# Will this change to a Trainium2 kernel pass its check?

The kernel runs 3 model parts in a row (aimv2, helium, llama1b) on the 8 cores of one Trainium2 chip. It is written with Tile and Bass and kept as a source tree under src/, which a build step joins into one file. The check builds it, runs it in the instruction-level simulator with the race detector on, and compares the outputs with a reference. The source before the change passes.

## The change

~~~diff
--- a/src/common/arena.py
+++ b/src/common/arena.py
@@ -20,12 +20,12 @@
     rows=(0, 1, 2, 3), q=4, k=5, v=6, table=7,
     scores=(0, 1, 2, 3), weights=(4, 7), mix=(5, 6), project=(7, 1, 2, 3),
     gate=(4, 4, 6, 4), up=(5, 5, 7, 5), hidden=(0, 1), down=((6, 7), (2, 3), (2, 3), (2, 3)),
-    fold=(2, 6, 2, 0), out=(2, 3, 0, 3),
+    fold=(2, 6, 2, 0), out=(2, 3, 3, 3),
 )
 HELIUM = SimpleNamespace(
     norm=(1, 0), raw=(6, 6, 4), swapped=(7, 7, 5), scores=((6, 7), (6, 7), (4, 5)), weights=(0, 1), project=(2, 6, 7),
 )
-LLAMA1B = SimpleNamespace(chain=3, qkv=2, past=2, values=2, keys=(2, 3, 4, 5))
+LLAMA1B = SimpleNamespace(chain=3, qkv=2, past=2, values=2, keys=(6, 7, 4, 5))
 class Arena:
     def __init__(self, nc, stack):
         self.nc = nc
--- a/src/helium/loads.py
+++ b/src/helium/loads.py
@@ -13,8 +13,7 @@
     k.stream.load("load_angles", loads)
 def load_front(k, b, after):
     low, high = rows(k, b, 0), rows(k, b, 1)
-    k.stream.load("load_helium", low[:1] + high, after=after)
-    k.stream.load("load_helium_kv", low[1:], queue="scalar", after=after)
+    k.stream.load("load_helium", [low[0], low[1], high[0], low[2], high[1], high[2]], after=after)
 def load_back(k, b, after):
     src = k.ins["helium_w_o"][:, :].rearrange("(k p) c -> p k c", p=P)
     k.stream.load("load_helium_o", pieces(b.wo, b.wo[:], src, 8), after=after)
--- a/src/llama1b/plan.py
+++ b/src/llama1b/plan.py
@@ -4,8 +4,8 @@
 from src.llama1b.config import HEAD, HEADS, KT, OUT, PAIRS, PAST, QUARTERS, ROWS, SEQS, TILES
 CACHE = {
     **per(2, "kc", [P, SEQS // 2, TILES, HEAD], BF16),
+    "keysT": ([P, PAIRS, PAST], BF16),
     "vc": ([P, SEQS, TILES, HEAD], BF16),
-    "keysT": ([P, PAIRS, PAST], BF16),
 }
 FRONT_A = {"wq": ([P, KT, HEADS * HEAD], BF16)}
 FRONT_B = {"wkv": ([P, CORES, 2, 2, HEAD], BF16)}
--- a/src/schedule.py
+++ b/src/schedule.py
@@ -96,23 +96,21 @@
         (turn, a, 3), (rotate, b, 0), (own, a, b, 0), (warm, 4, 3),
         (scores, b, 0, 0), (scores, b, 0, 1), (fold, a, 2), (send_z, a, 2), (warm, 4, 3), (divide, b, 0, 0), (weights, b, 0, 0, dve), (warm, 4, 1),
         (divide, b, 0, 1), (weights, b, 0, 1, dve), (warm, 4, 1), *mix(0),
-        (down, a, 3, dve, act), (send_down, a, 3), (a_up.squares, a, 0, act), (up, a, 0, 0), (a_fold.rows, a, 1),
-        (sq, a, b, 1, dve), (products, a, b, 1, 0), (sums, b, 1), (roots, b, 1), (products, a, b, 1, 1), (rounded, b, 1), (values, b, 1),
-        (a_up.sums, a, 0), (a_up.roots, a, 0),
+        (down, a, 3, dve, act), (send_down, a, 3), (a_up.squares, a, 0, act), (up, a, 0, 0), keys[0], (a_up.sums, a, 0), (a_up.roots, a, 0),
+        (up, a, 0, 1), (a_up.activate, a, 0), keys[1], (a_fold.rows, a, 1), (turn, a, 0), (warm, 3, 1),
         (h_project.run, b, 0), (l_loads.load_front, c, [b.mixR[0]]), (l_loads.load_cache, c, "k", [1], [b.mixR[0]]),
-        (swap, b, 1), (l_enter.pick, b, c), (l_enter.send, c), (table, b, 1), (rotate, b, 1), (own, a, b, 1),
-        (scores, b, 1, 0), (scores, b, 1, 1), keys[0], (fold, a, 3), (send_z, a, 3), keys[1], (up, a, 0, 1), (a_fold.rows, a, 2),
-        (l_enter.gain, c), (l_loads.load_cache, c, "v", [0, 1], [c.xR]), (l_loads.load_back, c, [c.xR]),
-        (divide, b, 1, 0), (divide, b, 1, 1), (l_qkv.products, c, 0), (l_enter.sums, c), (l_enter.roots, c), (a_up.activate, a, 0),
-        (l_qkv.tables, c), (l_qkv.scale_tables, c), (l_qkv.products, c, 1),
-        (l_qkv.rotate, c), (weights, b, 1, 0, act), (weights, b, 1, 1, act), keys[2], keys[3],
-        (l_scores.spread, c), *mix(1), (turn, a, 0), (a_fold.rows, a, 3), (outputs.send_first, a, b), (l_scores.scores, c), (sq, a, b, 2, dve),
+        (sq, a, b, 1, dve), (l_enter.pick, b, c), (l_enter.send, c), (products, a, b, 1, 0), (sums, b, 1), (roots, b, 1), (products, a, b, 1, 1),
+        (rounded, b, 1), (values, b, 1), (fold, a, 3), (send_z, a, 3), (swap, b, 1), (table, b, 1), keys[2], (a_fold.rows, a, 2),
+        (l_enter.gain, c), (l_loads.load_cache, c, "v", [0, 1], [c.xR]), (l_loads.load_back, c, [c.xR]), (rotate, b, 1), (own, a, b, 1),
+        (l_qkv.products, c, 0), (l_enter.sums, c), (l_enter.roots, c), (l_qkv.tables, c), (l_qkv.scale_tables, c), (l_qkv.products, c, 1),
+        (l_qkv.rotate, c), keys[3], (scores, b, 1, 0), (scores, b, 1, 1),
+        (l_scores.spread, c), (a_fold.rows, a, 3), (outputs.send_first, a, b), (warm, 2, 2), (l_scores.scores, c), (sq, a, b, 2, dve),
         (l_scores.exponents, c), (products, a, b, 2, 0), (sums, b, 2), (roots, b, 2), (products, a, b, 2, 1), (l_scores.divide, c), (rounded, b, 2),
         (l_mix.turn, c), (table, b, 2), (swap, b, 2), (values, b, 2),
-        (l_mix.values, c), (rotate, b, 2), (own, a, b, 2), (warm, 6, 2), (l_mix.lift, c), (l_mix.send, c),
-        (scores, b, 2, 0), (scores, b, 2, 1), (down, a, 0, dve, act), (send_down, a, 0), (divide, b, 2, 0), (divide, b, 2, 1),
-        (weights, b, 2, 0, dve), (weights, b, 2, 1, act), *mix(2), (outputs.store_first, a, b), (l_project.run, b, c), (h_project.run, b, 1), (fold, a, 0),
-        (a_fold.rows, a, 0), (warm, 3, 2), (h_project.run, b, 2),
+        (l_mix.values, c), (rotate, b, 2), (own, a, b, 2), (divide, b, 1, 0), (divide, b, 1, 1), (warm, 6, 2), (l_mix.lift, c), (l_mix.send, c),
+        (scores, b, 2, 0), (scores, b, 2, 1), (weights, b, 1, 0, dve), (weights, b, 1, 1, act), *mix(1), (divide, b, 2, 0), (divide, b, 2, 1),
+        (down, a, 0, dve, act), (send_down, a, 0), (weights, b, 2, 0, dve), (weights, b, 2, 1, act), *mix(2), (outputs.store_first, a, b),
+        (l_project.run, b, c), (h_project.run, b, 1), (fold, a, 0), (a_fold.rows, a, 0), (warm, 3, 2), (h_project.run, b, 2),
         (outputs.send_last, a, b, c), (outputs.store_last, a, b, c),
     ]
 
~~~

## Review

The diff reorders the last part of the list in src/schedule.py, moves keysT before vc in src/llama1b/plan.py and changes bank numbers in src/common/arena.py. The schedule hunk comes first: what do keys, mix and the surrounding entries stand for, and in what order do the entries run before the change?

~~~text
$ cat -n src/schedule.py | sed -n '50,118p'
50	        (gains.turn, 7, 1), CUT,
51	        (turn, a, 1), (copy, a, 1, dve), (squares, a, 1), (turn, a, 2), (copy, a, 2, dve), (squares, a, 2),
52	        (turn, a, 3), (copy, a, 3, dve), (squares, a, 3), (warm, 7, 1), (a_norm.roots, a), (l_loads.load_cache, c, "k", [0], []),
53	        (a_loads.load_own, a),
54	        (consts.rest,), (h_weights.constants, b), CUT,
55	    ]
56	def aimv2(k, a, b, c):
57	    act, dve = k.act, k.dve
58	    scores, exponents, weights, copy, mix, send_mix = a_att.scores, a_att.exponents, a_att.weights, a_att.copy, a_att.mix, a_att.send
59	    project, send_x1 = a_project.run, a_project.send
60	    gain = lambda lane, w, tiles: (a_up.gains, a, lane, w, tiles)
61	    scale = lambda lane, half, tiles: (h_weights.scale, b, lane, half, tiles)
62	    sq, up, sums, roots = a_up.squares, a_up.products, a_up.sums, a_up.roots
63	    activate, turn, down, send_down = a_up.activate, a_up.turn, a_down.run, a_down.send
64	    queries, keys, values = a_qkv.copy_queries, a_qkv.copy_keys, a_qkv.copy_values
65	    return [
66	        (a_qkv.gains_qk, a), (a_qkv.gains_v, a), (a_norm.diagonals, a), (a_qkv.products_qk, a),
67	        (a_qkv.products_v, a, range(6)), (queries, a, 1, 1), (keys, a), (queries, a, 2, 2),
68	        (scores, a, 1), (a_qkv.products_v, a, (6, 7)), (scores, a, 2), (scores, a, 3), (exponents, a, 1), (values, a),
69	        (queries, a, 0, 1), (scores, a, 0), (exponents, a, 2),
70	        (warm, 4, 2), (weights, a, 1), (exponents, a, 3), (warm, 5, 2), (copy, a, 1, dve), (mix, a, 1), (send_mix, a, 1),
71	        (weights, a, 2), (warm, 6, 1), (copy, a, 2, act), (exponents, a, 0), (mix, a, 2), (send_mix, a, 2),
72	        (weights, a, 3), (warm, 5, 2), (copy, a, 3, dve), (mix, a, 3), (send_mix, a, 3),
73	        (gains.turn, 4, 2), (weights, a, 0), (warm, 6, 1), (copy, a, 0, act), (warm, 4, 3),
74	        (project, a, 1), (send_x1, a, 1), gain(dve, a.wg, range(3)), (mix, a, 0),
75	        (project, a, 2), (send_x1, a, 2), (send_mix, a, 0), gain(dve, a.wg, range(3, 8)), gain(act, a.wu, range(2)),
76	        (project, a, 3), (send_x1, a, 3), gain(dve, a.wu, range(4, 8)), gain(act, a.wu, range(2, 4)), (warm, 4, 6),
77	        (sq, a, 1, dve), (h_loads.load_front, b, [a.x1R[1]]),
78	        (up, a, 1, 0), (sums, a, 1), (roots, a, 1), (up, a, 1, 1), (activate, a, 1),
79	        (up, a, 2, 0), (sq, a, 2, dve), (turn, a, 1), (h_weights.twice, b), (sums, a, 2), (roots, a, 2), (warm, 2, 1),
80	        (down, a, 1, dve, act), (send_down, a, 1),
81	        (up, a, 2, 1), scale(dve, 0, range(5)), (activate, a, 2), (sq, a, 3, act), (up, a, 3, 0), scale(dve, 0, (5, 6, 7)),
82	        (sums, a, 3), (roots, a, 3), (turn, a, 2), scale(act, 1, (0,)), (project, a, 0), scale(dve, 1, (5, 6, 7)), (warm, 2, 3),
83	        (a_fold.run, a, 1), (a_fold.send, a, 1), (send_x1, a, 0), scale(act, 1, (1, 2, 3)), (down, a, 2, act, act), (send_down, a, 2), scale(act, 1, (4,)),
84	        (h_weights.add_up, b, (0, 1, 2, 3, 5, 6, 7, 4)), (up, a, 3, 1), (h_weights.angles, b, (7, 6)), (activate, a, 3), (warm, 7, 1),
85	    ]
86	def helium(k, a, b, c):
87	    act, dve = k.act, k.dve
88	    scores, divide, weights, keys = h_att.scores, h_att.divide, h_att.weights, l_cache.steps(k, c)
89	    up, turn, down, send_down, fold, send_z = a_up.products, a_up.turn, a_down.run, a_down.send, a_fold.run, a_fold.send
90	    sq, products, sums, roots, rounded = h_norm.squares, h_qkv.products, h_norm.sums, h_norm.roots, h_qkv.rounded
91	    swap, values, table, rotate, own = h_qkv.swap, h_qkv.values, h_norm.table, h_qkv.rotate, h_project.own_columns
92	    mix = lambda t: [(h_att.mix, b, t, 0), (h_att.mix, b, t, 1), (h_att.send, b, t)]
93	    return [
94	        (sq, a, b, 0, act), (h_loads.load_back, b, [a.zR[0]]), (l_loads.load_queries, c, [a.zR[0]]),
95	        (products, a, b, 0, 0), (sums, b, 0), (roots, b, 0), (products, a, b, 0, 1), (rounded, b, 0), (values, b, 0), (swap, b, 0), (table, b, 0),
96	        (turn, a, 3), (rotate, b, 0), (own, a, b, 0), (warm, 4, 3),
97	        (scores, b, 0, 0), (scores, b, 0, 1), (fold, a, 2), (send_z, a, 2), (warm, 4, 3), (divide, b, 0, 0), (weights, b, 0, 0, dve), (warm, 4, 1),
98	        (divide, b, 0, 1), (weights, b, 0, 1, dve), (warm, 4, 1), *mix(0),
99	        (down, a, 3, dve, act), (send_down, a, 3), (a_up.squares, a, 0, act), (up, a, 0, 0), (a_fold.rows, a, 1),
100	        (sq, a, b, 1, dve), (products, a, b, 1, 0), (sums, b, 1), (roots, b, 1), (products, a, b, 1, 1), (rounded, b, 1), (values, b, 1),
101	        (a_up.sums, a, 0), (a_up.roots, a, 0),
102	        (h_project.run, b, 0), (l_loads.load_front, c, [b.mixR[0]]), (l_loads.load_cache, c, "k", [1], [b.mixR[0]]),
103	        (swap, b, 1), (l_enter.pick, b, c), (l_enter.send, c), (table, b, 1), (rotate, b, 1), (own, a, b, 1),
104	        (scores, b, 1, 0), (scores, b, 1, 1), keys[0], (fold, a, 3), (send_z, a, 3), keys[1], (up, a, 0, 1), (a_fold.rows, a, 2),
105	        (l_enter.gain, c), (l_loads.load_cache, c, "v", [0, 1], [c.xR]), (l_loads.load_back, c, [c.xR]),
106	        (divide, b, 1, 0), (divide, b, 1, 1), (l_qkv.products, c, 0), (l_enter.sums, c), (l_enter.roots, c), (a_up.activate, a, 0),
107	        (l_qkv.tables, c), (l_qkv.scale_tables, c), (l_qkv.products, c, 1),
108	        (l_qkv.rotate, c), (weights, b, 1, 0, act), (weights, b, 1, 1, act), keys[2], keys[3],
109	        (l_scores.spread, c), *mix(1), (turn, a, 0), (a_fold.rows, a, 3), (outputs.send_first, a, b), (l_scores.scores, c), (sq, a, b, 2, dve),
110	        (l_scores.exponents, c), (products, a, b, 2, 0), (sums, b, 2), (roots, b, 2), (products, a, b, 2, 1), (l_scores.divide, c), (rounded, b, 2),
111	        (l_mix.turn, c), (table, b, 2), (swap, b, 2), (values, b, 2),
112	        (l_mix.values, c), (rotate, b, 2), (own, a, b, 2), (warm, 6, 2), (l_mix.lift, c), (l_mix.send, c),
113	        (scores, b, 2, 0), (scores, b, 2, 1), (down, a, 0, dve, act), (send_down, a, 0), (divide, b, 2, 0), (divide, b, 2, 1),
114	        (weights, b, 2, 0, dve), (weights, b, 2, 1, act), *mix(2), (outputs.store_first, a, b), (l_project.run, b, c), (h_project.run, b, 1), (fold, a, 0),
115	        (a_fold.rows, a, 0), (warm, 3, 2), (h_project.run, b, 2),
116	        (outputs.send_last, a, b, c), (outputs.store_last, a, b, c),
117	    ]
~~~

The old list finishes divide and weights for token tile 1 before values(b,2) at line 111; the new list runs products, rounded, swap, values, rotate and own for tile 2 first. The entries scores, divide, weights and mix come from h_att, imported in this file as helium attention, likely src/helium/attention.py. Which tiles and banks do they read and write, and are those kept per tile index?

~~~text
$ cat -n src/helium/attention.py | sed -n '1,70p'
1	from src.common import attention
2	from src.common.arena import HELIUM
3	from src.common.types import P
4	from src.helium.config import HEADS
5	def slot(t, h):
6	    return (t * HEADS + h) % 3
7	def scores(k, b, t, h):
8	    nc, number, i, keys = k.nc, HELIUM.scores[t][h], t * HEADS + h, (t + 1) * P
9	    bank = k.bank[number]
10	    k.take(k.pe, number)
11	    k.pe.wait(b.at["rotated", t])
12	    nc.tensor.matmul(bank[:, 0:keys], b.qkT[:, h, t * P : keys], b.qkT[:, HEADS, 0:keys], start=True, stop=False)
13	    n = k.pe.add(nc.tensor.matmul(bank[:, t * P : keys], k.consts.ident[:], k.consts.causal[:], start=False, stop=True))
14	    k.pe.over(b.qkT)
15	    k.take(k.act, ("P", slot(t, h)))
16	    scale = (b.rq[t], b.at["scale", t], b.shift[i])
17	    b.at["powered", i] = attention.exponents(k, number, keys, b.nmax[i], b.P[slot(t, h)], b.rsum[i], n, scale)
18	    k.act.over(b.rq[t])
19	def divide(k, b, t, h):
20	    i = t * HEADS + h
21	    b.at["divided", i] = attention.divide(k, (t + 1) * P, b.P[slot(t, h)], b.rsum[i], b.rinv[i], b.at["powered", i])
22	def weights(k, b, t, h, lane):
23	    number, i, keys, s = HELIUM.weights[h], t * HEADS + h, (t + 1) * P, slot(t, h)
24	    n = attention.turn(k, number, keys, b.P[s], b.at.get(("divided", i)))
25	    k.give(n, ("P", s))
26	    k.take(lane, ("PT", s))
27	    b.at["copied", i] = attention.copy(k, number, keys, b.PT[s], n, lane)
28	def mix(k, b, t, h):
29	    number, i, s = HELIUM.scores[t][h], t * HEADS + h, slot(t, h)
30	    bank = k.bank[number]
31	    n = attention.mix(k, number, (t + 1) * P, b.v, b.PT[s], b.at["copied", i], b.at["scaled", t])
32	    k.give(n, ("PT", s))
33	    k.act.wait(n)
34	    k.give(k.act.add(k.nc.scalar.copy(b.mixs[t][:, h, :], bank[:, 0:P])), number)
35	    k.act.over(bank, b.mixs[t])
36	def send(k, b, t):
37	    k.exchange.gather(b.mixR[t][:], b.mixs[t][:], "R p h c -> S p R h c")
~~~

Lines 5 to 37 show three P slots, (t*HEADS+h)%3, taken in scores and given in weights; mix gives the score bank. The new list puts scores(b,2,1) before weights(b,1,0), and warm on bank 6 before mix(1). Where are take, give and warm defined?

~~~text
$ grep -rnE 'def (take|give|warm|exponents|divide|turn|over|wait|add)\(|HEADS = |\("PT?", |LLAMA1B\.(keys|chain|qkv|past|values)|AIMV2\.out' src
src/aimv2/norm.py:5:def turn(k, p, t):
src/aimv2/plan.py:22:HEADS = {
src/aimv2/fold.py:17:    nc, number, bank = k.nc, AIMV2.out[t], k.bank[AIMV2.out[t]]
src/aimv2/attention.py:12:def exponents(k, p, t):
src/aimv2/mlp_up.py:54:def turn(k, p, t):
src/common/warm.py:1:def warm(k, number, n):
src/common/gains.py:25:def turn(k, number, which):
src/common/core.py:15:    def take(self, lane, *names):
src/common/core.py:24:    def give(self, mark, *names):
src/common/lanes.py:20:    def add(self, inst):
src/common/lanes.py:24:    def wait(self, *marks):
src/common/lanes.py:31:    def over(self, *tensors):
src/common/attention.py:4:def exponents(k, number, keys, nmax, weights, total, scored, scale=None):
src/common/attention.py:21:def divide(k, keys, weights, total, inverse, powered):
src/common/attention.py:26:def turn(k, number, keys, weights, divided):
src/common/softmax.py:4:def exponents(nc, out, scores, negated, total, scale=1.0):
src/common/softmax.py:6:def divide(k, p, total, inverse):
src/llama1b/mix.py:4:BANK, MIX = LLAMA1B.chain, LLAMA1B.values
src/llama1b/mix.py:5:def turn(k, c):
src/llama1b/project.py:4:BANK = LLAMA1B.chain
src/llama1b/enter.py:5:BANK = LLAMA1B.chain
src/llama1b/cache.py:4:BANKS = LLAMA1B.keys
src/llama1b/cache.py:5:def turn(k, c, first, number, lane, copy):
src/llama1b/scores.py:5:TURN, PASTS, NEW = LLAMA1B.chain, LLAMA1B.past, LLAMA1B.chain
src/llama1b/scores.py:45:def exponents(k, c):
src/llama1b/scores.py:59:def divide(k, c):
src/llama1b/qkv.py:5:BANK = LLAMA1B.qkv
src/helium/config.py:1:TOKENS, HEAD, HEADS = 384, 128, 2
src/helium/attention.py:15:    k.take(k.act, ("P", slot(t, h)))
src/helium/attention.py:19:def divide(k, b, t, h):
src/helium/attention.py:25:    k.give(n, ("P", s))
src/helium/attention.py:26:    k.take(lane, ("PT", s))
src/helium/attention.py:32:    k.give(n, ("PT", s))
~~~

The grep placed take and give in src/common/core.py at lines 15 and 24, and shows HEADS = 2 for helium, so slots for i = 2 and i = 5 are both 2. What does take do when the last holder has not yet given, and does anything refuse that order?

~~~text
$ cat -n src/common/core.py | sed -n '1,60p'
1	from src.common.arena import Arena
2	from src.common.consts import Consts
3	from src.common.lanes import Lanes
4	from src.common.stream import Stream
5	class Core(Lanes):
6	    def __init__(self, tc, ins, outs, stack):
7	        super().__init__(tc)
8	        self.nc, self.ins, self.outs = tc.nc, ins, outs
9	        self.arena = Arena(tc.nc, stack)
10	        self.bank = self.arena.bank
11	        self.consts = Consts(self.arena, self.touched)
12	        self.stream = Stream(tc)
13	        self.exchange = None
14	        self.held, self.busy = {}, set()
15	    def take(self, lane, *names):
16	        self.wait_for(lane, *names)
17	        for name in names:
18	            if isinstance(name, int):
19	                assert name not in self.busy, f"bank {name} is still in use"
20	                self.busy.add(name)
21	    def wait_for(self, lane, *names):
22	        assert not self.busy & set(names), f"of banks {names} one is still in use"
23	        lane.wait(*(self.held.get(name) for name in names))
24	    def give(self, mark, *names):
25	        for name in names:
26	            self.held[name] = mark
27	            self.busy.discard(name)
28	        return mark
~~~

The earlier grep placed exponents, divide and turn in src/common/attention.py. On which engines do exponents, divide, turn and copy run, and which marks do they wait for?

~~~text
$ cat -n src/common/attention.py | sed -n '1,60p'
1	from src.common import matmul, softmax
2	from src.common.arena import wide
3	from src.common.types import ALU, P
4	def exponents(k, number, keys, nmax, weights, total, scored, scale=None):
5	    nc, bank = k.nc, k.bank[number]
6	    k.dve.wait(scored)
7	    n = k.dve.add(softmax.negated_max(nc, nmax[:], bank[:, 0:keys]))
8	    factor, shift = 1.0, nmax
9	    if scale:
10	        factors, ready, shift = scale
11	        k.dve.wait(n, ready)
12	        n = k.dve.add(nc.vector.tensor_scalar(shift[:], nmax[:], factors[:], None, ALU.mult))
13	        k.dve.over(nmax, factors)
14	        factor = factors[:]
15	    k.act.wait(n)
16	    n = k.act.add(softmax.exponents(nc, weights[:, 0:keys], bank[:, 0:keys], shift[:], total[:], factor))
17	    k.act.over(bank, shift, weights, total)
18	    return k.give(n, number)
19	def turned(bank, keys):
20	    return wide(bank)[:, 0:keys].rearrange("p (j c) -> p j c", c=P)
21	def divide(k, keys, weights, total, inverse, powered):
22	    k.dve.wait(powered)
23	    n = softmax.divide(k, weights[:, 0:keys], total[:], inverse[:])
24	    k.dve.over(weights, total, inverse)
25	    return n
26	def turn(k, number, keys, weights, divided):
27	    bank = k.bank[number]
28	    k.take(k.pe, number)
29	    k.pe.wait(divided)
30	    n = k.pe.add(matmul.turn_blocks(k.nc, turned(bank, keys), weights, k.consts.ident, matmul.even_blocks(keys // P)))
31	    k.pe.over(weights, bank)
32	    return n
33	def copy(k, number, keys, out, ready, lane):
34	    bank = k.bank[number]
35	    lane.wait(ready)
36	    src, dst = turned(bank, keys), out[:, 0 : keys // P, :]
37	    inst = k.nc.scalar.copy(dst, src) if lane is k.act else k.nc.vector.tensor_copy(dst, src)
38	    n = k.give(lane.add(inst), number)
39	    lane.over(bank, out)
40	    return n
41	def mix(k, number, keys, values, weights, *ready):
42	    k.take(k.pe, number)
43	    k.pe.wait(*ready)
44	    pairs = [(values[:, j, :], weights[:, j, :]) for j in range(keys // P)]
45	    n = k.pe.add(matmul.accumulate(k.nc, k.bank[number][:, 0:P], pairs))
46	    k.pe.over(weights, values, k.bank[number])
47	    return n
~~~

The earlier grep placed wait, add and over in src/common/lanes.py, which attention.py calls on pe and act. What does each of the three emit: a semaphore wait, an increment, or a release of a tile?

~~~text
$ cat -n src/common/lanes.py | sed -n '1,60p'
1	from contextlib import contextmanager
2	from dataclasses import dataclass
3	@dataclass(frozen=True)
4	class Mark:
5	    lane: "Lane"
6	    section: int
7	    n: int
8	def flat(marks):
9	    for m in marks:
10	        if isinstance(m, tuple):
11	            yield from flat(m)
12	        elif m is not None:
13	            yield m
14	class Lane:
15	    def __init__(self, tc, engine, name):
16	        self.engine, self.sem = engine, tc.alloc_semaphore(name)
17	        self.n, self.section, self.done = 0, 0, None
18	    def begin(self, section, done):
19	        self.n, self.section, self.done = 0, section, done
20	    def add(self, inst):
21	        inst.then_inc(self.sem, 1)
22	        self.n += 1
23	        return Mark(self, self.section, self.n)
24	    def wait(self, *marks):
25	        last = {}
26	        for m in flat(marks):
27	            if m.section == self.section and m.n > last.get(m.lane.sem.num, m).n - 1:
28	                last[m.lane.sem.num] = m
29	        for m in last.values():
30	            self.engine.wait_ge(m.lane.sem, m.n)
31	    def over(self, *tensors):
32	        self.done.setdefault((self.sem, self.n), []).extend(t[:] for t in tensors)
33	class Lanes:
34	    def __init__(self, tc):
35	        nc = tc.nc
36	        self.tc, self.sections = tc, 0
37	        self.touched = {}
38	        self.pe = Lane(tc, nc.tensor, "pe")
39	        self.act = Lane(tc, nc.scalar, "act")
40	        self.dve = Lane(tc, nc.vector, "dve")
41	        self.pool = Lane(tc, nc.gpsimd, "pool")
42	        self.all = (self.pe, self.act, self.dve, self.pool)
43	    @contextmanager
44	    def section(self, name):
45	        self.sections += 1
46	        self.touched.clear()
47	        done = {}
48	        for lane in self.all:
49	            lane.begin(self.sections, done)
50	        with self.tc.tile_critical(name=name, done=done):
51	            yield
52	            for lane in self.all:
53	                if lane.n:
54	                    lane.over(*self.touched.values())
~~~

The marks are semaphore counts: take waits only for the mark of the last give, so scores(b,2,1), now ahead of weights(b,1,0), has no P-slot wait from it, while a bank still busy trips an assert. The hunk in src/common/arena.py changes banks: which numbers do the steps between scores(b,1,0) and mix(1) use, and how is memory placed?

~~~text
$ cat -n src/common/arena.py | sed -n '1,80p'
1	from types import SimpleNamespace
2	from src.common.types import BF16, F32, P
3	SLAB = 207 * 1024
4	BANKS = 8
5	K = 1024
6	ENTRY, ENTRY_KEYS, ENTRY_END = 0, 16 * K, 24 * K
7	WEIGHTS1, WEIGHTS1_END = 24 * K, 49 * K
8	WORK1, WORK1_END = 49 * K, 88 * K
9	SOFTMAX1 = WORK1
10	HEADS1 = WORK1 + 8 * K
11	HIDDEN1, HIDDEN1_END = WORK1 + 12 * K, WORK1 + 12 * K + 7040
12	DOWN1 = WORK1_END - 11 * K
13	WEIGHTS2, WEIGHTS2_END = 88 * K, 112 * K
14	TWIN2, TWIN2_END = WEIGHTS2 + 8 * K, WEIGHTS2 + 16 * K
15	WORK2, WORK2_END = 112 * K, 132 * K
16	CONSTS, CONSTS_END = 132 * K, 136 * K
17	RECEIVE, RECEIVE_END = 136 * K, 206 * K
18	assert RECEIVE_END <= SLAB
19	AIMV2 = SimpleNamespace(
20	    rows=(0, 1, 2, 3), q=4, k=5, v=6, table=7,
21	    scores=(0, 1, 2, 3), weights=(4, 7), mix=(5, 6), project=(7, 1, 2, 3),
22	    gate=(4, 4, 6, 4), up=(5, 5, 7, 5), hidden=(0, 1), down=((6, 7), (2, 3), (2, 3), (2, 3)),
23	    fold=(2, 6, 2, 0), out=(2, 3, 0, 3),
24	)
25	HELIUM = SimpleNamespace(
26	    norm=(1, 0), raw=(6, 6, 4), swapped=(7, 7, 5), scores=((6, 7), (6, 7), (4, 5)), weights=(0, 1), project=(2, 6, 7),
27	)
28	LLAMA1B = SimpleNamespace(chain=3, qkv=2, past=2, values=2, keys=(2, 3, 4, 5))
29	class Arena:
30	    def __init__(self, nc, stack):
31	        self.nc = nc
32	        self.slab = stack.enter_context(nc.sbuf_tensor("slab", [P, SLAB // 2], BF16))
33	        self.base = nc.sbuf_base - SLAB
34	        self.bank = [stack.enter_context(nc.psum_tensor(f"bank{i}", [P, 512], F32)) for i in range(BANKS)]
35	        self.used = {}
36	    def place(self, name, shape, dtype, at, end=SLAB):
37	        size = 2 if dtype == BF16 else 4
38	        for n in shape[1:]:
39	            size *= n
40	        assert at % 64 == 0 and at + size <= end, (name, at, size, end)
41	        tensor = self.nc.alloc_sbuf_tensor_at(name, list(shape), dtype, offset=self.base + at)
42	        self.used[name] = (at, at + size)
43	        return tensor, -(-(at + size) // 64) * 64
44	    def lay(self, places, at, end, prefix=""):
45	        out = {}
46	        for name, (shape, dtype) in places.items():
47	            out[name], at = self.place(prefix + name, shape, dtype, at, end)
48	        return out, at
49	def wide(bank):
50	    return bank.bitcast(BF16)
~~~

Line 26 gives HELIUM.weights = (0, 1) and banks (4, 5) for the new list's scores(b,2); exponents gives the bank back, so mix retakes it. CACHE order sets offsets. Where are P, CACHE, keysT and vc placed, in which plan lines?

~~~text
$ grep -rnE 'CACHE|keysT|\"vc\"|\"P\"|per\(3|load_cache|def warm|def steps|SOFTMAX|\.place\(|\.lay\(|PIECES|wait_for\(' src
src/aimv2/plan.py:21:SOFTMAX = {**per(TILES, "P", [P, TOKENS], BF16), **per(TILES, "PT", [P, TILES, P], BF16)}
src/aimv2/plan.py:62:        self.lay(ENTRY, arena.ENTRY, arena.ENTRY_KEYS)
src/aimv2/plan.py:63:        self.lay(TURNED, arena.ENTRY_KEYS, arena.ENTRY_END)
src/aimv2/plan.py:64:        self.lay(SQUARES, arena.ENTRY_KEYS, arena.ENTRY_END)
src/aimv2/plan.py:65:        self.lay(WEIGHTS, arena.WEIGHTS1, arena.WEIGHTS1_END)
src/aimv2/plan.py:66:        self.lay(SOFTMAX, arena.SOFTMAX1, arena.HEADS1)
src/aimv2/plan.py:67:        self.lay(HEADS, arena.HEADS1, arena.HIDDEN1)
src/aimv2/plan.py:68:        self.lay(ROWS, arena.HIDDEN1, arena.HIDDEN1_END)
src/aimv2/plan.py:69:        self.lay(WORK, arena.HIDDEN1_END, arena.DOWN1)
src/aimv2/plan.py:70:        self.lay(DOWN, arena.DOWN1, arena.WORK1_END)
src/schedule.py:52:        (turn, a, 3), (copy, a, 3, dve), (squares, a, 3), (warm, 7, 1), (a_norm.roots, a), (l_loads.load_cache, c, "k", [0], []),
src/schedule.py:102:        (h_project.run, b, 0), (l_loads.load_front, c, [b.mixR[0]]), (l_loads.load_cache, c, "k", [1], [b.mixR[0]]),
src/schedule.py:105:        (l_enter.gain, c), (l_loads.load_cache, c, "v", [0, 1], [c.xR]), (l_loads.load_back, c, [c.xR]),
src/common/warm.py:1:def warm(k, number, n):
src/common/warm.py:3:    k.wait_for(k.pe, number, "blank")
src/common/arena.py:9:SOFTMAX1 = WORK1
src/common/arena.py:47:            out[name], at = self.place(prefix + name, shape, dtype, at, end)
src/common/gains.py:11:        self.entry, _ = arena_.place("gain_entry", [PARTS, STEP * P], BF16, arena.HIDDEN1, arena.HIDDEN1_END)
src/common/gains.py:12:        self.first, at = arena_.place("gain_rows1", [8, P], BF16, at, end)
src/common/gains.py:13:        self.second, at = arena_.place("gain_rows2", [16, P], BF16, at, end)
src/common/gains.py:14:        self.third, self.end = arena_.place("gain_rows3", [PAIRS, 2 * P], BF16, at, end)
src/common/core.py:16:        self.wait_for(lane, *names)
src/common/core.py:21:    def wait_for(self, lane, *names):
src/common/consts.py:22:        self.tensors, self.end = arena_.lay(PLACES, arena.CONSTS, arena.CONSTS_END)
src/common/places.py:7:        tensors, at = self.arena.lay(places, at, end, self.prefix)
src/common/places.py:16:        at = self.lay(places, at, end)
src/llama1b/plan.py:5:CACHE = {
src/llama1b/plan.py:7:    "vc": ([P, SEQS, TILES, HEAD], BF16),
src/llama1b/plan.py:8:    "keysT": ([P, PAIRS, PAST], BF16),
src/llama1b/plan.py:46:        self.lay(CACHE, arena.ENTRY, arena.ENTRY_END)
src/llama1b/plan.py:47:        self.lay(FRONT_A, arena.TWIN2, arena.TWIN2_END)
src/llama1b/plan.py:48:        self.lay(SPREAD, self.lay(FRONT_B, arena.WEIGHTS1, arena.WEIGHTS1 + 4 * arena.K), arena.WEIGHTS1 + 6 * arena.K)
src/llama1b/plan.py:49:        self.lay(BACK, arena.RECEIVE, arena.RECEIVE + 8 * arena.K)
src/llama1b/plan.py:50:        self.lay(EARLY, work_at, arena.WORK2_END)
src/llama1b/plan.py:52:        self.lay(TURN_A, rows, rows + 1408)
src/llama1b/plan.py:53:        self.lay(TURN_B, rows + 2 * 1408, rows + 3 * 1408)
src/llama1b/plan.py:54:        self.lay(TURNED, rows + 4 * 1408, rows + 4 * 1408 + 704)
src/llama1b/plan.py:55:        self.lay(TAIL, self.receive(RECEIVE, receive_at, arena.RECEIVE_END), arena.SLAB)
src/llama1b/cache.py:17:    dst = c.keysT[:, first : first + 2, :].rearrange("p j (t c) -> p j t c", t=TILES)
src/llama1b/cache.py:19:    lane.over(bank, c.keysT)
(52 lines in all)
~~~

The grep printed no three-fold P and was cut at 40 of 52 lines, but it showed places in the aimv2 and llama1b plan files; CACHE is laid at ENTRY. scores and weights index b.P by slot, where b is the helium plan, likely src/helium/plan.py. How many P tiles does it lay, at what width, and where do its other tiles lie?

~~~text
$ cat -n src/helium/plan.py | sed -n '1,64p'
1	from src.common import arena
2	from src.common.places import Places, per
3	from src.common.types import BF16, CORES, F32, P
4	from src.helium.config import COLUMNS, HEADS, KT, OUT, OUT_KT, TILES
5	WEIGHTS = {
6	    "wqkv": ([P, KT, COLUMNS], BF16),
7	    "wtwin": ([P, KT, COLUMNS], BF16),
8	    "wo": ([P, OUT_KT, OUT], BF16),
9	}
10	WORK = {
11	    "cosn": ([P, TILES, 64], BF16),
12	    "sinn": ([P, TILES, 64], BF16),
13	    "twice": ([P, 2, TILES, 64, 2], BF16),
14	    "angles": ([P, 2, TILES * P], BF16),
15	    "onesf": ([P, P], F32),
16	    "qkT": ([P, HEADS + 1, TILES * P], BF16),
17	    "v": ([P, TILES, P], BF16),
18	    **per(TILES, "zown", [P, 2, P], BF16),
19	    **per(TILES, "diag", [P, P], F32),
20	    **per(2, "qkb", [P, 3 * P], BF16),
21	    **per(TILES, "mixs", [P, HEADS, P], BF16),
22	    **per(TILES, "ys", [P, OUT], BF16),
23	    **per(TILES, "mean", [P, 1], F32),
24	    **per(TILES, "r", [P, 1], F32),
25	    **per(TILES, "rq", [P, 1], F32),
26	    **per(TILES * HEADS, "shift", [P, 1], F32),
27	    **per(TILES * HEADS, "nmax", [P, 1], F32),
28	    **per(TILES * HEADS, "rsum", [P, 1], F32),
29	    **per(TILES * HEADS, "rinv", [P, 1], F32),
30	}
31	SOFTMAX = {**per(3, "P", [P, TILES * P], BF16), **per(3, "PT", [P, TILES, P], BF16)}
32	SQUARES = per(2, "sq", [P, KT, P], BF16)
33	ROTARY = {"turnA": ([P, 3, P], F32), "turnB": ([P, 3, P], F32)}
34	KEYS = {"turnK": ([P, P], F32)}
35	RECEIVE = {
36	    **per(TILES, "mixR", [P, CORES, HEADS, P], BF16),
37	    **per(TILES, "yN", [P, CORES, OUT], BF16),
38	}
39	class Plan(Places):
40	    def __init__(self, arena_, receive_at):
41	        super().__init__(arena_, "h_")
42	        self.at = {}
43	        self.lay(WEIGHTS, arena.WEIGHTS2, arena.WEIGHTS2_END)
44	        self.work_end = self.lay({**WORK, **KEYS}, arena.WORK2, arena.WORK2_END)
45	        self.lay(ROTARY, self.lay(SOFTMAX, arena.SOFTMAX1, arena.HEADS1), arena.HEADS1)
46	        self.lay(SQUARES, arena.HEADS1, arena.HIDDEN1)
47	        self.receive_end = self.receive(RECEIVE, receive_at, arena.RECEIVE_END)
~~~

Line 31 lists three P tiles of 384 columns and line 45 lays them at SOFTMAX1, so i = 2 and i = 5 share one tile. The grep put CACHE at line 46 of src/llama1b/plan.py. With keysT moved before vc, which offsets do both get?

~~~text
$ cat -n src/llama1b/plan.py | sed -n '1,64p'
1	from src.common import arena
2	from src.common.places import Places, per
3	from src.common.types import BF16, CORES, F32, P
4	from src.llama1b.config import HEAD, HEADS, KT, OUT, PAIRS, PAST, QUARTERS, ROWS, SEQS, TILES
5	CACHE = {
6	    **per(2, "kc", [P, SEQS // 2, TILES, HEAD], BF16),
7	    "vc": ([P, SEQS, TILES, HEAD], BF16),
8	    "keysT": ([P, PAIRS, PAST], BF16),
9	}
10	FRONT_A = {"wq": ([P, KT, HEADS * HEAD], BF16)}
11	FRONT_B = {"wkv": ([P, CORES, 2, 2, HEAD], BF16)}
12	BACK = {"wo": ([P, KT, OUT], BF16)}
13	EARLY = {
14	    "cosn": ([SEQS, 32], BF16),
15	    "sinn": ([SEQS, 32], BF16),
16	    "xs": ([P, 2, SEQS], BF16),
17	    "ownT": ([SEQS, QUARTERS, P], BF16),
18	    "mixq": ([P, QUARTERS, HEAD], BF16),
19	    "trigr": ([SEQS, 2, 2, 32], F32),
20	}
21	TURN_A = {"turnA": ([SEQS, HEADS + 1, HEAD], F32), "vnew": ([SEQS, HEAD], BF16)}
22	TURN_B = {"turnB": ([SEQS, HEADS + 1, HEAD], F32), "knew": ([P, SEQS], BF16)}
23	TURNED = {"turned": ([SEQS, HEADS + 1, HEAD], BF16)}
24	SPREAD = {
25	    "spread": ([P, PAIRS * (ROWS + 8)], BF16),
26	    "trig": ([SEQS, 2, 2, 32], F32),
27	}
28	TAIL = {
29	    "sq": ([P, KT, SEQS], BF16),
30	    "xg": ([P, KT, SEQS], BF16),
31	    "weights": ([ROWS, PAST + SEQS], BF16),
32	    "weightsT": ([P, TILES, ROWS], BF16),
33	    "mixs": ([P, 2, SEQS], BF16),
34	    "ys": ([SEQS, OUT], BF16),
35	    "mean": ([SEQS, 1], F32),
36	    "r": ([SEQS, 1], F32),
37	    "nmax": ([ROWS, 3], F32),
38	    "rsum": ([ROWS, 3], F32),
39	    "rinv": ([ROWS, 1], F32),
40	}
41	RECEIVE = {"xR": ([P, CORES, 2, SEQS], BF16), "mixR": ([P, CORES, 2, SEQS], BF16), "yN": ([SEQS, CORES, OUT], BF16)}
42	class Plan(Places):
43	    def __init__(self, arena_, work_at, receive_at):
44	        super().__init__(arena_, "l_")
45	        self.at = {}
46	        self.lay(CACHE, arena.ENTRY, arena.ENTRY_END)
47	        self.lay(FRONT_A, arena.TWIN2, arena.TWIN2_END)
48	        self.lay(SPREAD, self.lay(FRONT_B, arena.WEIGHTS1, arena.WEIGHTS1 + 4 * arena.K), arena.WEIGHTS1 + 6 * arena.K)
49	        self.lay(BACK, arena.RECEIVE, arena.RECEIVE + 8 * arena.K)
50	        self.lay(EARLY, work_at, arena.WORK2_END)
51	        rows = arena.HIDDEN1
52	        self.lay(TURN_A, rows, rows + 1408)
53	        self.lay(TURN_B, rows + 2 * 1408, rows + 3 * 1408)
54	        self.lay(TURNED, rows + 4 * 1408, rows + 4 * 1408 + 704)
55	        self.lay(TAIL, self.receive(RECEIVE, receive_at, arena.RECEIVE_END), arena.SLAB)
~~~

CACHE starts at ENTRY (0): both kc tiles first, then vc and keysT, which trade places; those lines give names, not numeric sizes. The earlier grep showed src/aimv2/plan.py laying ENTRY up to ENTRY_KEYS at line 62 and both TURNED and SQUARES from ENTRY_KEYS to ENTRY_END at lines 63 and 64. Which aimv2 tiles share bytes with the new keysT and vc places?

~~~text
$ cat -n src/aimv2/plan.py | sed -n '1,76p'
1	from src.aimv2.config import HIDDEN, KT, PARTS, STEP, TILES, TOKENS
2	from src.common import arena
3	from src.common.places import Places, per
4	from src.common.types import BF16, CORES, F32, P
5	ENTRY = {
6	    **per(TILES, "x", [P, KT * P], BF16),
7	    **per(2, "junk", [P, KT * P], BF16),
8	    "diag": ([P, 2, TILES, P], BF16),
9	    "table": ([P, TOKENS], F32),
10	}
11	TURNED = {"hT": ([P, KT, TOKENS], BF16)}
12	SQUARES = per(TILES, "sq", [P, KT, P], BF16)
13	WEIGHTS = {
14	    **per(PARTS, "w1", [P, 2, STEP, P], BF16),
15	    "w1v": ([P, KT, P], BF16),
16	    "wo": ([P, KT, P], BF16),
17	    "wg": ([P, KT, HIDDEN], BF16),
18	    "wu": ([P, KT, HIDDEN], BF16),
19	    "wd": ([P, 3, KT * P], BF16),
20	}
21	SOFTMAX = {**per(TILES, "P", [P, TOKENS], BF16), **per(TILES, "PT", [P, TILES, P], BF16)}
22	HEADS = {
23	    "qT": ([P, TOKENS], BF16),
24	    "kT": ([P, TOKENS], BF16),
25	    "v": ([P, TILES, P], BF16),
26	}
27	ROWS = {
28	    **per(2, "tanh", [P, HIDDEN], F32),
29	    **per(2, "gate", [P, HIDDEN], F32),
30	    **per(2, "hid", [P, HIDDEN], BF16),
31	}
32	WORK = {
33	    "xs": ([P, TILES, P], BF16),
34	    **per(TILES, "mixs", [P, P], BF16),
35	    **per(TILES, "x1f", [P, P], F32),
36	    **per(TILES, "x1s", [P, P], BF16),
37	    **per(TILES, "ys", [P, P], BF16),
38	    **per(TILES, "yn", [P, P], BF16),
39	    "ssq": ([P, TILES], F32),
40	    "r": ([P, TILES], F32),
41	    "high": ([P, TILES], BF16),
42	    "low": ([P, TILES], F32),
43	    **per(TILES, "nmax", [P, 1], F32),
44	    **per(TILES, "rsum", [P, 1], F32),
45	    **per(TILES, "rinv", [P, 1], F32),
46	    **per(TILES, "mean", [P, 1], F32),
47	    **per(TILES, "rh", [P, 1], F32),
48	    **per(TILES, "c", [P, 1], F32),
49	}
50	DOWN = {**per(TILES, "dns", [P, KT, P], BF16), **per(TILES, "hidT", [P, 3, P], BF16)}
51	RECEIVE = {
52	    **per(TILES, "mixR", [P, CORES, P], BF16),
53	    **per(TILES, "x1R", [P, CORES, P], BF16),
54	    **per(TILES, "dnR", [P, CORES, P], BF16),
55	    **per(TILES - 1, "zR", [P, CORES, P], BF16),
56	    **per(TILES, "yN", [P, CORES, P], BF16),
57	}
58	class Plan(Places):
59	    def __init__(self, arena_):
60	        super().__init__(arena_, "a_")
61	        self.at = {}
62	        self.lay(ENTRY, arena.ENTRY, arena.ENTRY_KEYS)
63	        self.lay(TURNED, arena.ENTRY_KEYS, arena.ENTRY_END)
64	        self.lay(SQUARES, arena.ENTRY_KEYS, arena.ENTRY_END)
65	        self.lay(WEIGHTS, arena.WEIGHTS1, arena.WEIGHTS1_END)
66	        self.lay(SOFTMAX, arena.SOFTMAX1, arena.HEADS1)
67	        self.lay(HEADS, arena.HEADS1, arena.HIDDEN1)
68	        self.lay(ROWS, arena.HIDDEN1, arena.HIDDEN1_END)
69	        self.lay(WORK, arena.HIDDEN1_END, arena.DOWN1)
70	        self.lay(DOWN, arena.DOWN1, arena.WORK1_END)
71	        self.receive_end = self.receive(RECEIVE, arena.RECEIVE, arena.RECEIVE_END)
~~~

Lines 62 to 64 lay x, junk, diag and table from 0 and TURNED and SQUARES at ENTRY_KEYS; the lines did not show when they are last used. A busy bank would stop the build through the assert in core.py, and chain bank 3 now also carries AIMV2.out[2]. Which llama1b functions hold a bank across entries of the list?

~~~text
$ grep -rnE '^def |k\.(take|give|wait_for)\(' src/llama1b
src/llama1b/mix.py:5:def turn(k, c):
src/llama1b/mix.py:8:    k.take(pe, BANK)
src/llama1b/mix.py:17:    k.take(dve, "llama tables")
src/llama1b/mix.py:20:    c.at["weights turned"] = k.give(dve.add(nc.vector.tensor_copy(c.weightsT[:], past)), BANK)
src/llama1b/mix.py:22:def values(k, c):
src/llama1b/mix.py:26:    k.take(pe, MIX)
src/llama1b/mix.py:40:    c.at["mixed"] = k.give(act.add(nc.scalar.copy(c.mixq[:], src)), MIX)
src/llama1b/mix.py:42:def lift(k, c):
src/llama1b/mix.py:45:    k.take(pe, BANK)
src/llama1b/mix.py:55:    k.give(act.add(nc.scalar.copy(c.mixs[:], bank[:, 0 : 2 * SEQS].rearrange("p (h b) -> p h b", h=2))), BANK)
src/llama1b/mix.py:57:def send(k, c):
src/llama1b/project.py:5:def run(k, b, c):
src/llama1b/project.py:7:    k.take(k.pe, BANK)
src/llama1b/project.py:12:    k.give(k.act.add(nc.scalar.copy(c.ys[:], out)), BANK)
src/llama1b/enter.py:6:def pick(k, b, c):
src/llama1b/enter.py:8:    k.take(k.pe, BANK)
src/llama1b/enter.py:16:    k.give(k.act.add(nc.scalar.copy(c.xs[:], bank[:, 0 : 2 * SEQS].rearrange("p (j c) -> p j c", j=2))), BANK)
src/llama1b/enter.py:18:def send(k, c):
src/llama1b/enter.py:20:def gain(k, c):
src/llama1b/enter.py:28:def sums(k, c):
src/llama1b/enter.py:30:def roots(k, c):
src/llama1b/cache.py:5:def turn(k, c, first, number, lane, copy):
src/llama1b/cache.py:7:    k.take(k.pe, number)
src/llama1b/cache.py:18:    c.at["keys", first] = k.give(lane.add(copy(dst, out)), number)
src/llama1b/cache.py:20:def steps(k, c):
src/llama1b/scores.py:6:def spread(k, c):
src/llama1b/scores.py:9:    k.take(pe, TURN)
src/llama1b/scores.py:21:        k.take(lane, "llama tables")
src/llama1b/scores.py:31:    c.at["spread"] = k.give(tuple(done), TURN)
src/llama1b/scores.py:32:def scores(k, c):
src/llama1b/scores.py:35:    k.take(pe, PASTS, NEW)
src/llama1b/scores.py:45:def exponents(k, c):
src/llama1b/scores.py:57:    c.at["powered"] = k.give(n, PASTS, NEW)
src/llama1b/scores.py:59:def divide(k, c):
src/llama1b/loads.py:4:def load_cache(k, c, which, halves, after):
src/llama1b/loads.py:9:def pairs(ap):
src/llama1b/loads.py:11:def load_queries(k, c, after):
src/llama1b/loads.py:13:def load_front(k, c, after):
src/llama1b/loads.py:19:def load_back(k, c, after):
src/llama1b/qkv.py:7:def tables(k, c):
(46 lines in all)
~~~

The grep showed that the printed llama1b takes of banks 2 and 3 are given back in the same function, except in scores.py, where the take at line 35 and the give at line 57 lie in two entries with (sq, a, b, 2, dve) between them; the helium bank holds outside attention.py and the aimv2 holds were not opened. Does the check report the unordered accesses to P slot 2?

## Verdict

1. The change moves weights and mix of helium tile 1 behind scores(b,2,0) and scores(b,2,1), moves its divide behind own(b,2), swaps vc and keysT, and renumbers banks.

2. src/helium/attention.py:6 gives slot (t*2+h)%3. scores(b,1,0) is i = 2 and scores(b,2,1) is i = 5; both use P slot 2, one of three tiles (src/helium/plan.py:31).

3. Before, weights(b,1,0) gave the slot (line 25) ahead of scores(b,2,1).

4. Now the take comes first. core.py:21-23 can wait only for a recorded give, and slot 2 has none yet; the assert covers integer bank names alone. No wait is emitted.

5. act writes exponents of i = 5 into P slot 2. The divide of i = 2 is earlier on dve, and act waits for a later dve mark, so that pair is ordered. The PE turn of i = 2 comes after the scores matmul and waits for that divide and for bank 0, whose last give is older. Nothing orders its read with the act write: a data race, likely with wrong weights too.

6. Banks: exponents gives its score bank back (src/common/attention.py:18), so warm on bank 6 meets no holder from scores. The printed llama1b holds are short. Helium raw and swapped holds and the aimv2 holds remain open, as do the last uses below keysT and vc and the merged load order; each weighs less than step 5.

Forecast: data race.

## The check

~~~text
tile_stack_aimv2_helium_llama1b.py: 45 modules, 1637 lines
E   concourse.bass_interp.WorkerRaceCondition: Worker process crashed during simulation: 1 (exit code 1), 2 (exit code 1), 3 (exit code 1), 4 (exit code 1), 5 (exit code 1), 7 (exit code 1), 8 (exit code 1)
E   Worker 1 raised bass_rust.RaceCondition: Single-core race (core 0)
E   WRITE(timed_kernel/h_P2_280) without proper synchronization with prior op READ(timed_kernel/h_P2_280) which is PE instruction #801, but this WRITE is only synchronized with PE instructions through #800.
E   Prior Instruction I-2762 :  PE Matmult wait:S[dve]>=168 out=[dt.bfloat16@bank0_set:[[1024, 128], [1, 128]]] in=[dt.bfloat16@timed_kernel/ident_94_set:[[128, 128], [1, 128]], dt.bfloat16@timed_kernel/h_P2_280_set:[[384, 128], [1, 128]]] start_tensor_calc=True stop_tensor_calc=True is_transpose=True tile_size=(128, 128) tile_position=(0, 0)  layer=timed_kernel
E   Current Instruction I-2761 : ACT Activation wait:S[pe]>=127 out=[dt.bfloat16@timed_kernel/h_P2_280_set:[[384, 128], [1, 384]], dt.float32@timed_kernel/h_rsum5_270_set:[[1, 128], [1, 1]]] in=[dt.float32@bank5_set:[[512, 128], [1, 384]], dt.float32@timed_kernel/h_shift5_258_set:[[1, 128], [1, 1]], dt.float32@timed_kernel/h_rq2_252_set:[[1, 128], [1, 1]], 0] func=ActivationFunctionType.Exp  update:S[act]++1 layer=timed_kernel
E   Prior READ AP: PhysicalAccessPattern(ap=[[384, 128], [1, 128]], offset=0, dtype=dt.bfloat16, dynamic_ap_info=None, memref='timed_kernel/h_P2_280', memsetref='timed_kernel/h_P2_280_set', shape_register=None, bass_ap=None)
E   Current WRITE AP: PhysicalAccessPattern(ap=[[384, 128], [1, 384]], offset=0, dtype=dt.bfloat16, dynamic_ap_info=None, memref='timed_kernel/h_P2_280', memsetref='timed_kernel/h_P2_280_set', shape_register=None, bass_ap=None)
E   Shadow view of prior READ:278
E   Shadow view of current WRITE:1384
E   Prior Instruction Traceback:
E     File "test_sim_stack_aimv2_helium_llama1b.py", line 1161, in test_tile_stack_aimv2_helium_llama1b
E       _rtest()
E     File "test_sim_stack_aimv2_helium_llama1b.py", line 867, in test_tile_stack_aimv2_helium_llama1b
E       _ret = tile_stack_aimv2_helium_llama1b_kernel(tc, ins, outs)
E     File "src/main.py:14, in tile_stack_aimv2_helium_llama1b_kernel
E       schedule__run(tc, ins, outs)
E     File "src/schedule.py:41, in schedule__run
E       common_play__play(k, "helium", schedule__helium(k, a, b, c))
E     File "src/common/play.py:17, in common_play__play
E       flush()
E     File "src/common/play.py:10, in flush
E       fn(k, *args)
E     File "src/helium/attention.py:24, in helium_attention__weights
E       n = common_attention__turn(k, number, keys, b.P[s], b.at.get(("divided", i)))
E     File "src/common/attention.py:30, in common_attention__turn
E       n = k.pe.add(common_matmul__turn_blocks(k.nc, common_attention__turned(bank, keys), weights, k.consts.ident, common_matmul__even_blocks(keys // common_types__P)))
E     File "src/common/matmul.py:12, in common_matmul__turn_blocks
E       inst = nc.tensor.transpose(out[0:w, j, :], src[:, first : first + w], ident[0:rows, 0:rows])
E   Current Instruction Traceback:
E     File "test_sim_stack_aimv2_helium_llama1b.py", line 1161, in test_tile_stack_aimv2_helium_llama1b
E       _rtest()
E     File "test_sim_stack_aimv2_helium_llama1b.py", line 867, in test_tile_stack_aimv2_helium_llama1b
E       _ret = tile_stack_aimv2_helium_llama1b_kernel(tc, ins, outs)
E     File "src/main.py:14, in tile_stack_aimv2_helium_llama1b_kernel
E       schedule__run(tc, ins, outs)
E     File "src/schedule.py:41, in schedule__run
E       common_play__play(k, "helium", schedule__helium(k, a, b, c))
E     File "src/common/play.py:17, in common_play__play
E       flush()
E     File "src/common/play.py:10, in flush
...
E     File "src/common/softmax.py:5, in common_softmax__exponents
E       return nc.scalar.activation(out, scores, common_types__ACT.Exp, bias=negated, scale=scale, accum_out=total)
E   caused by RuntimeError: in instruction I-2761: OpDebugInfo(OpDebugInfoData { op_name: None, tensorizer_id: None, filename: Some("tile_stack_aimv2_helium_llama1b.py"), lineno: Some(318), bass_funcname: Some("common_softmax__exponents"), kernel_name: Some("test_tile_stack_aimv2_helium_llama1b:timed_kernel"), 
E   (The other workers' errors are in this exception's `raised`, and on stderr.)
1 failed
~~~

## Finding the cause

The check reports ACT exponents of i = 5 writing h_P2 without an order after the PE turn of i = 2, from slot 2. One fix puts weights(b,1,0) ahead of scores(b,2,1). What is the exact text of the changed list lines, and does anything between them need the present order?

~~~text
$ cat -n src/schedule.py | sed -n '86,116p'
86	def helium(k, a, b, c):
87	    act, dve = k.act, k.dve
88	    scores, divide, weights, keys = h_att.scores, h_att.divide, h_att.weights, l_cache.steps(k, c)
89	    up, turn, down, send_down, fold, send_z = a_up.products, a_up.turn, a_down.run, a_down.send, a_fold.run, a_fold.send
90	    sq, products, sums, roots, rounded = h_norm.squares, h_qkv.products, h_norm.sums, h_norm.roots, h_qkv.rounded
91	    swap, values, table, rotate, own = h_qkv.swap, h_qkv.values, h_norm.table, h_qkv.rotate, h_project.own_columns
92	    mix = lambda t: [(h_att.mix, b, t, 0), (h_att.mix, b, t, 1), (h_att.send, b, t)]
93	    return [
94	        (sq, a, b, 0, act), (h_loads.load_back, b, [a.zR[0]]), (l_loads.load_queries, c, [a.zR[0]]),
95	        (products, a, b, 0, 0), (sums, b, 0), (roots, b, 0), (products, a, b, 0, 1), (rounded, b, 0), (values, b, 0), (swap, b, 0), (table, b, 0),
96	        (turn, a, 3), (rotate, b, 0), (own, a, b, 0), (warm, 4, 3),
97	        (scores, b, 0, 0), (scores, b, 0, 1), (fold, a, 2), (send_z, a, 2), (warm, 4, 3), (divide, b, 0, 0), (weights, b, 0, 0, dve), (warm, 4, 1),
98	        (divide, b, 0, 1), (weights, b, 0, 1, dve), (warm, 4, 1), *mix(0),
99	        (down, a, 3, dve, act), (send_down, a, 3), (a_up.squares, a, 0, act), (up, a, 0, 0), keys[0], (a_up.sums, a, 0), (a_up.roots, a, 0),
100	        (up, a, 0, 1), (a_up.activate, a, 0), keys[1], (a_fold.rows, a, 1), (turn, a, 0), (warm, 3, 1),
101	        (h_project.run, b, 0), (l_loads.load_front, c, [b.mixR[0]]), (l_loads.load_cache, c, "k", [1], [b.mixR[0]]),
102	        (sq, a, b, 1, dve), (l_enter.pick, b, c), (l_enter.send, c), (products, a, b, 1, 0), (sums, b, 1), (roots, b, 1), (products, a, b, 1, 1),
103	        (rounded, b, 1), (values, b, 1), (fold, a, 3), (send_z, a, 3), (swap, b, 1), (table, b, 1), keys[2], (a_fold.rows, a, 2),
104	        (l_enter.gain, c), (l_loads.load_cache, c, "v", [0, 1], [c.xR]), (l_loads.load_back, c, [c.xR]), (rotate, b, 1), (own, a, b, 1),
105	        (l_qkv.products, c, 0), (l_enter.sums, c), (l_enter.roots, c), (l_qkv.tables, c), (l_qkv.scale_tables, c), (l_qkv.products, c, 1),
106	        (l_qkv.rotate, c), keys[3], (scores, b, 1, 0), (scores, b, 1, 1),
107	        (l_scores.spread, c), (a_fold.rows, a, 3), (outputs.send_first, a, b), (warm, 2, 2), (l_scores.scores, c), (sq, a, b, 2, dve),
108	        (l_scores.exponents, c), (products, a, b, 2, 0), (sums, b, 2), (roots, b, 2), (products, a, b, 2, 1), (l_scores.divide, c), (rounded, b, 2),
109	        (l_mix.turn, c), (table, b, 2), (swap, b, 2), (values, b, 2),
110	        (l_mix.values, c), (rotate, b, 2), (own, a, b, 2), (divide, b, 1, 0), (divide, b, 1, 1), (warm, 6, 2), (l_mix.lift, c), (l_mix.send, c),
111	        (scores, b, 2, 0), (scores, b, 2, 1), (weights, b, 1, 0, dve), (weights, b, 1, 1, act), *mix(1), (divide, b, 2, 0), (divide, b, 2, 1),
112	        (down, a, 0, dve, act), (send_down, a, 0), (weights, b, 2, 0, dve), (weights, b, 2, 1, act), *mix(2), (outputs.store_first, a, b),
113	        (l_project.run, b, c), (h_project.run, b, 1), (fold, a, 0), (a_fold.rows, a, 0), (warm, 3, 2), (h_project.run, b, 2),
114	        (outputs.send_last, a, b, c), (outputs.store_last, a, b, c),
115	    ]
~~~

The changed lines show no entry between scores(b,2,0) and scores(b,2,1) that needs them adjacent, and mix(1) follows later. outputs.send_first moved ahead of mix(1) as well. Which tiles does outputs send and store?

~~~text
$ grep -rnE 'def |wait|gather|send|store|mix|yN|ys' src/outputs.py
2:def rows(a, t):
3:    return a.yN[t], lambda r: a.yN[t][:, r, :], a.yn[t][:]
4:def block(b, t):
5:    return b.yN[t], lambda r: b.yN[t][:, r, :], b.ys[t][:]
6:def y0(k, a, t):
7:    return k.outs[0][t * P : (t + 1) * P, :].rearrange("p (r c) -> p r c", c=P), a.yN[t][:]
8:def y1(k, b, t):
9:    return k.outs[1][t * P : (t + 1) * P, :], b.yN[t][:]
10:def send_first(k, a, b):
12:def store_first(k, a, b):
13:    k.exchange.store([y0(k, a, 1), y0(k, a, 2), y0(k, a, 3), y1(k, b, 0)])
14:def send_last(k, a, b, c):
15:    k.exchange.gather(c.yN[:], c.ys[:], "R b c -> S b R c")
18:def store_last(k, a, b, c):
20:    early = a.mixR + a.x1R + a.dnR + a.zR + a.yN[1:] + b.mixR + b.yN[:1] + [c.xR, c.mixR, *c.kc, c.vc, c.wo, c.wq, c.wkv, b.wo]
22:    k.exchange.store([y0(k, a, 0), y1(k, b, 1), (k.outs[2][:, :], c.yN[:]), y1(k, b, 2)])
~~~

The list's helium entries besides scores also hold banks and tiles between entries. As before the change, other entries lie between products of tile 1 and its swap, table and rotate. Which banks and names do the helium functions take and give, so that moving one weights entry stays free of a busy bank?

~~~text
$ grep -rnE '^def |(take|give|wait_for)\(|number =|HELIUM\.' src/helium
src/helium/norm.py:5:def squares(k, a, b, t, lane):
src/helium/norm.py:8:    k.take(lane, ("sq", t % 2))
src/helium/norm.py:11:def sums(k, b, t):
src/helium/norm.py:12:    b.at["summed", t] = n = norms.sums(k, HELIUM.norm[t % 2], b.sq[t % 2], STAT, b.at["squared", t])
src/helium/norm.py:13:    k.give(n, ("sq", t % 2))
src/helium/norm.py:14:def roots(k, b, t):
src/helium/norm.py:16:    n = norms.root(k, HELIUM.norm[t % 2], b.mean[t], b.r[t], EPS, b.at["summed", t])
src/helium/norm.py:22:def table(k, b, t):
src/helium/norm.py:23:    number = HELIUM.norm[t % 2]
src/helium/norm.py:24:    k.take(k.pe, number)
src/helium/config.py:11:def z_tile(a, t):
src/helium/project.py:5:def own_columns(k, a, b, t):
src/helium/project.py:8:def run(k, b, t):
src/helium/project.py:9:    nc, number = k.nc, HELIUM.project[t]
src/helium/project.py:11:    k.take(k.pe, number)
src/helium/project.py:19:    b.at["projected", t] = k.give(k.act.add(nc.scalar.copy(b.ys[t][:], out)), number)
src/helium/attention.py:5:def slot(t, h):
src/helium/attention.py:7:def scores(k, b, t, h):
src/helium/attention.py:8:    nc, number, i, keys = k.nc, HELIUM.scores[t][h], t * HEADS + h, (t + 1) * P
src/helium/attention.py:10:    k.take(k.pe, number)
src/helium/attention.py:15:    k.take(k.act, ("P", slot(t, h)))
src/helium/attention.py:19:def divide(k, b, t, h):
src/helium/attention.py:22:def weights(k, b, t, h, lane):
src/helium/attention.py:23:    number, i, keys, s = HELIUM.weights[h], t * HEADS + h, (t + 1) * P, slot(t, h)
src/helium/attention.py:25:    k.give(n, ("P", s))
src/helium/attention.py:26:    k.take(lane, ("PT", s))
src/helium/attention.py:28:def mix(k, b, t, h):
src/helium/attention.py:29:    number, i, s = HELIUM.scores[t][h], t * HEADS + h, slot(t, h)
src/helium/attention.py:32:    k.give(n, ("PT", s))
src/helium/attention.py:34:    k.give(k.act.add(k.nc.scalar.copy(b.mixs[t][:, h, :], bank[:, 0:P])), number)
src/helium/attention.py:36:def send(k, b, t):
src/helium/weights.py:3:def scale(k, b, lane, half, tiles):
src/helium/weights.py:5:    k.take(lane, "gains2")
src/helium/weights.py:15:def add_up(k, b, tiles):
src/helium/weights.py:20:def twice(k, b):
src/helium/weights.py:26:def angles(k, b, numbers):
src/helium/weights.py:31:        k.take(k.pe, number)
src/helium/weights.py:39:        k.give(n, number, "angles")
src/helium/weights.py:41:def constants(k, b):
src/helium/loads.py:4:def rows(k, b, half):
(61 lines in all)
~~~

The printed helium lines show no give in norm.py for the bank that table takes at line 24. weights uses banks 0 and 1 and scores of tile 2 uses banks 4 and 5, so weights(b,1,0) can likely stand between the two scores entries. The output lines of outputs.py show no use of the P tiles. Does this order clear the reported race, and does another access then surface?

The message names h_P2: an ACT exponent write (rsum5, so i = 5, scores(b,2,1)) against an earlier PE transpose read (src/helium/attention.py:24, weights(b,1,0), i = 2). Both have slot 2, by (t*2+h)%3. At src/helium/attention.py:15 take waits only for the mark already recorded by give at line 25. The change's line 111 of src/schedule.py puts scores(b,2,1) before weights(b,1,0), so slot 2 has no recorded mark and ACT waits for PE only up to the scores matmul, which precedes the transposes. The assert in core.py guards integer banks, not slots, so the build let it through. Placing weights(b,1,0) between the two scores entries records the mark first.

~~~diff
--- a/src/schedule.py
+++ b/src/schedule.py
@@ -108,7 +108,7 @@
         (l_scores.exponents, c), (products, a, b, 2, 0), (sums, b, 2), (roots, b, 2), (products, a, b, 2, 1), (l_scores.divide, c), (rounded, b, 2),
         (l_mix.turn, c), (table, b, 2), (swap, b, 2), (values, b, 2),
         (l_mix.values, c), (rotate, b, 2), (own, a, b, 2), (divide, b, 1, 0), (divide, b, 1, 1), (warm, 6, 2), (l_mix.lift, c), (l_mix.send, c),
-        (scores, b, 2, 0), (scores, b, 2, 1), (weights, b, 1, 0, dve), (weights, b, 1, 1, act), *mix(1), (divide, b, 2, 0), (divide, b, 2, 1),
+        (scores, b, 2, 0), (weights, b, 1, 0, dve), (scores, b, 2, 1), (weights, b, 1, 1, act), *mix(1), (divide, b, 2, 0), (divide, b, 2, 1),
         (down, a, 0, dve, act), (send_down, a, 0), (weights, b, 2, 0, dve), (weights, b, 2, 1, act), *mix(2), (outputs.store_first, a, b),
         (l_project.run, b, c), (h_project.run, b, 1), (fold, a, 0), (a_fold.rows, a, 0), (warm, 3, 2), (h_project.run, b, 2),
         (outputs.send_last, a, b, c), (outputs.store_last, a, b, c),
~~~

The race on h_P2 should go away, because ACT now waits for the PE transposes of i = 2 before it writes the exponents of i = 5. The check likely passes; the reordered aimv2 and llama1b entries, not all of which were opened, are the remaining risk.

~~~text
tile_stack_aimv2_helium_llama1b.py: 45 modules, 1637 lines
Relative error of output 0 in the simulator: 3.684e-03
Relative error of output 1 in the simulator: 6.046e-03
Relative error of output 2 in the simulator: 7.651e-03
1 passed
~~~

## Why

In src/helium/attention.py, slot(t, h) gives i = 2 (tile 1, head 0) and i = 5 (tile 2, head 1) the same tile, h_P2. weights records a mark for the slot; the take in scores waits for the mark recorded last, if it is of the current section (src/common/lanes.py:27). The changed src/schedule.py listed scores(b,2,1) before weights(b,1,0), so no mark for slot 2 existed at that take. The race detector named the ACT exponent write to h_P2 as unordered with the PE transpose read. Moving weights(b,1,0) alone between the two scores entries made the check pass.

In these runs, the order with scores(b,2,1) ahead of weights(b,1,0) raced on h_P2, while the two passing orders, the original and the repaired, list weights(b,1,0) first.

Read before the verdict: src/schedule.py:50-118, src/helium/attention.py:1-70, src/common/core.py:1-60, src/common/attention.py:1-60, src/common/lanes.py:1-60, src/common/arena.py:1-80, src/helium/plan.py:1-64, src/llama1b/plan.py:1-64, src/aimv2/plan.py:1-76.
